# Will this change to a Trainium2 kernel pass its check?

The kernel runs 3 model parts in a row (gte, moonl, ernie) on the 8 cores of one Trainium2 chip. It is written with Tile and Bass and kept as a source tree under src/, which a build step joins into one file. The check builds it, runs it in the instruction-level simulator with the race detector on, and compares the outputs with a reference. The source before the change passes.

## The change

~~~diff
--- a/src/gte/side.py
+++ b/src/gte/side.py
@@ -60,7 +60,7 @@
     k.nc.vector.wait_ge(k.s.su, SUMS + 3)
     norms.ln_dve_sum(k, k.g.x1F[:], received(k)[:, 2], k.g.zbS[:], k.g.zS[:])
 def sums(k):
-    return k.bank.f32(6, SIDE, at=256), k.bank.f32(1, SIDE, at=256)
+    return k.bank.f32(7, SIDE, at=256), k.bank.f32(1, SIDE, at=256)
 def pe_mean(k):
     norms.ln_pe_mean(k, [(k.s.zb, 3, k.g.zbS[:])], sums(k)[0])
 def dve_center(k):
--- a/src/moonl/first.py
+++ b/src/moonl/first.py
@@ -63,38 +63,40 @@
     pe.wait_ge(s.fh, 1)
     pe.wait_ge(s.xf1, 3 * GOT)
     half(k, m.mwg, 4)
+def pe_up(k):
+    half(k, k.m.mwu, 5)
 def pe(k):
     pe, m, s = k.nc.tensor, k.m, k.s
-    half(k, m.mwu, 5)
-    side.pe_squares(k)
     pe.wait_ge(s.fa, 2)
     out = k.bank.f32(6, 8 * COLS).rearrange("p (m c) -> p m c", m=8)
     for f in range(len(HIDDEN)):
         for i in range(8):
             last = pe.matmul(out[:, i], m.mwd[:, f, i * 128 : i * 128 + 128], m.fhid[:, f, :], start=f == 0 and i == 0, stop=f == len(HIDDEN) - 1 and i == 7)
-        k.fill(1)
     last.then_inc(s.fd, 1)
-    k.fill(26)
+    side.pe_mean(k)
+    side.pe_squares(k)
+    k.fill(32)
     side.pe_rows(k)
 def act(k):
     act, m, s = k.nc.scalar, k.m, k.s
     act.preload_act_table(CFG.FUNC)
-    side.act_squares(k)
     act.wait_ge(s.fg, 1)
     act.activation(m.fact[:], k.bank.f32(4, len(HIDDEN) * COLS), CFG.FUNC).then_inc(s.fa, 1)
     act.preload_act_table_set(TABLES)
-    side.act_rstd(k)
-def dve(k):
+def dve_hidden(k):
     dve, m, s = k.nc.vector, k.m, k.s
     dve.wait_ge(s.fg, 2)
     dve.wait_ge(s.fa, 1)
     dve.tensor_tensor(m.fhid[:].rearrange("p f c -> p (f c)"), m.fact[:], k.bank.f32(5, len(HIDDEN) * COLS), op=ALU.mult).then_inc(s.fa, 1)
+def dve(k):
+    dve, m, s = k.nc.vector, k.m, k.s
     dve.wait_ge(s.fd, 1)
     dve.tensor_copy(m.fpart[:].rearrange("p b (m n) -> p b m n", m=8), down(k)).then_inc(s.fp, 1)
     for j, x in enumerate((0, 1)):
         b = SLOT.index(x)
         dve.tensor_tensor(columns(m.fu[:, j]), columns(residual(k)[:, b]), down(k)[:, b], op=ALU.add).then_inc(s.fs, 1)
     flat = lambda ap: ap.rearrange("p j n -> p (j n)")
+    side.dve_center(k)
     side.dve_out(k)
     for x in range(1, 4):
         dve.wait_ge(s.fs, x + 1)
--- a/src/moonl/oproj.py
+++ b/src/moonl/oproj.py
@@ -1,4 +1,4 @@
-from src.common import exchange, warm
+from src.common import exchange
 from src.common.consts import col
 from src.common.exchange import GOT
 from src.common.isa import ALU, cast
@@ -23,21 +23,21 @@
     for r in range(8):
         last = pe.transpose(k.bank.bf(6, 512)[:, 64 * r : 64 * r + 64], m.mixR[:, r, :], k.c.id[:64, :64])
     last.then_inc(s.mtd, 1)
-    warm.keep(k, 2, 1)
+    first.pe_gate(k)
     pe.wait_ge(s.mtd, 4)
     for j in range(8):
         for r in range(8):
             last = pe.matmul(out(k)[:, j, :], m.mwo[:, r, j * 128 : j * 128 + 128], m.mixT[:, r, :], start=r == 0, stop=r == 7)
     last.then_inc(s.op, 1)
-    first.pe_gate(k)
+    first.pe_up(k)
     rms_pe(k, 2, 2, m.sq2[:], k.bank.f32(1, 64), range(8))
-    side.pe_mean(k)
 def act(k):
     m, s = k.m, k.s
     first.act_norm(k)
     keys.act(k, keys.LATE)
     k.nc.scalar.wait_ge(s.mtd, 3)
     k.nc.scalar.copy(m.mixT[:].rearrange("p r n -> p (r n)"), k.bank.bf(6, 512)).then_inc(s.mtd, 1)
+    first.act(k)
     k.nc.scalar.wait_ge(s.rx, 2)
     rms_act(k, 2, 2, m.x2[:], m.sq2[:], m.rs2[:], k.bank.f32(1, 64), 8, k.c.eps[:, 1:2])
 def dve(k):
@@ -52,8 +52,8 @@
         dve.tensor_tensor(m.x2[:, a : b + 1], out(k)[:, a : b + 1], x(k, a, b), op=ALU.add).then_inc(s.rx, 1)
     dve.wait_ge(s.rx, 2)
     dve.tensor_tensor(m.xg2[:], m.x2[:], cast(col(k, "moonl_g_m"), 64), op=ALU.mult).then_inc(s.ng, 1)
+    first.dve_hidden(k)
     rms_dve(k, 2, 2, m.xg2[:], m.rs2[:], m.h2[:, 0])
-    side.dve_center(k)
 def pool(k):
     first.pool_send(k)
     k.nc.gpsimd.wait_ge(k.s.no, H2)
--- a/src/schedule.py
+++ b/src/schedule.py
@@ -39,9 +39,9 @@
     items += [gate(s.s_x1, 3 * SENT)] + out_w + gate_up[:3]
     items += [gate(s.s_part, 3 * SENT), gate(s.gt, 4)] + gate_up[3:] + keys[:3]
     items += [gate(s.s_lat, 4 * SENT), gate(s.up, 4)] + keys[3:] + [gate(s.mz, 1)] + down_w + e_loads.key_value_w(k)
-    items += [gate(s.vp, 4)] + values[:3] + [gate(s.s_mmix, SENT)] + e_keys.gates(gate, s, 8) + queries[:2]
-    items += [gate(s.s_h2, 3 * SENT)] + e_keys.gates(gate, s, len(e_keys.GROUPS)) + queries[2:]
-    last = [gate(s.s_f2, 4 * SENT)] + values[3:] + e_loads.out_w(k)
+    items += [gate(s.vp, 4)] + values[:3] + [gate(s.s_mmix, SENT), gate(s.fh, 1)] + e_keys.gates(gate, s, 8) + queries[:2]
+    items += e_keys.gates(gate, s, len(e_keys.GROUPS)) + queries[2:]
+    last = [gate(s.s_h2, 3 * SENT), gate(s.s_f2, 4 * SENT)] + values[3:] + e_loads.out_w(k)
     return items, last + e_loads.gate_w(k) + e_loads.up_w(k) + e_loads.down_w(k)
 def sp(k):
     nc, s = k.nc, k.s
@@ -140,7 +140,8 @@
     m_ahead.act_exp(k)
     attention.act(k, k.ma)
     m_oproj.act(k)
-    m_first.act(k)
+    g_side.act_squares(k)
+    g_side.act_rstd(k)
     e_qkv.act(k)
     m_mlp.act_up(k, (0,))
     e_attn.act(k)
~~~

## Review

The change moves the gate and up matmuls, the activation and the hidden product earlier and moves the side mean into PSUM bank 7. What do lines 1-80 of src/moonl/first.py hold before the change, and which semaphores and banks do they touch?

~~~text
$ cat -n src/moonl/first.py | sed -n '1,80p'
1	from src.common import exchange
2	from src.common.consts import col
3	from src.common.exchange import GOT
4	from src.common.isa import ALU, BF, F32, cast, spread
5	from src.common.norms import TABLES, rms_act, rms_pe
6	from src.common.stream import landed
7	from src.ernie import keys
8	from src.gte import side
9	from src.moonl.config import CFG, FIRST, HIDDEN
10	from src.moonl.inp import x
11	SLOT = (1, 0, 2, 3)
12	OWN = SLOT.index(0)
13	N = 8 * FIRST
14	COLS = len(SLOT) * FIRST
15	def normed(k):
16	    return k.m.hF[:, :, 0 : N // 2].bitcast(BF).rearrange("p b (t n) -> p b t n", t=8)
17	def residual(k):
18	    return k.m.hF[:, :, N // 2 : N // 2 + N]
19	def down(k):
20	    return k.bank.f32(6, 8 * COLS).rearrange("p (m b n) -> p b m n", m=8, b=len(SLOT))
21	def columns(ap):
22	    return ap.rearrange("p (t n) -> p t n", t=8)
23	def own(k):
24	    return columns(residual(k)[:, OWN])
25	def dve_residual(k, out):
26	    dve = k.nc.vector
27	    dve.wait_ge(k.s.fw, 5)
28	    for a, b in ((0, 6), (6, 8)):
29	        dve.tensor_tensor(own(k)[:, a:b], out[:, a:b, 0:FIRST], x(k, a, b - 1)[:, :, 0:FIRST], op=ALU.add).then_inc(k.s.fx, 1)
30	def act_norm(k):
31	    act, m, s = k.nc.scalar, k.m, k.s
32	    act.wait_ge(s.fx, 2)
33	    rms_act(k, 2, 1, own(k), columns(m.fsq[:]), m.frs[:], k.bank.f32(3, FIRST, at=480), 8, k.c.eps[:, 1:2])
34	def pe_squares(k):
35	    rms_pe(k, 2, 1, columns(k.m.fsq[:]), k.bank.f32(3, FIRST, at=480), range(8))
36	def dve_norm(k):
37	    dve, m, s = k.nc.vector, k.m, k.s
38	    dve.wait_ge(s.fx, 2)
39	    dve.tensor_tensor(columns(m.fxg[:]), own(k), cast(col(k, "moonl_g_m"), FIRST), op=ALU.mult).then_inc(s.ng, 1)
40	    dve.wait_ge(s.ng, 4)
41	    dve.wait_ge(s.nr, 4)
42	    dve.tensor_tensor(normed(k)[:, OWN], columns(m.fxg[:]), spread(m.frs[:], 1, 8), op=ALU.mult).then_inc(s.fh, 1)
43	def pool_send(k):
44	    m, s = k.m, k.s
45	    k.nc.gpsimd.wait_ge(s.fh, 1)
46	    exchange.to_die(k, [(x, m.hF[:, SLOT.index(x)], m.hF[:, OWN], s.xf1) for x in range(1, 4)], s.sent)
47	def pool_clear(k):
48	    k.nc.gpsimd.wait_ge(k.s.op, 1)
49	    k.nc.gpsimd.memset(k.m.mwd[:, 5], 0.0).then_inc(k.s.mz, 1)
50	    k.nc.gpsimd.memset(k.m.land1[:].bitcast(F32), 0.0).then_inc(k.s.mz, 1)
51	def half(k, w, b):
52	    out = k.bank.f32(b, len(HIDDEN) * COLS).rearrange("p (f b n) -> p f b n", f=len(HIDDEN), b=len(SLOT))
53	    for f, first in enumerate(HIDDEN):
54	        for t in range(8):
55	            last = k.nc.tensor.matmul(out[:, f], w[:, t, first : first + 128], normed(k)[:, :, t, :], start=t == 0, stop=t == 7)
56	    last.then_inc(k.s.fg, 1)
57	def pe_gate(k):
58	    pe, m, s = k.nc.tensor, k.m, k.s
59	    for name in ("mwg", "mwu", "mwd"):
60	        landed(k, pe, name)
61	    pe.wait_ge(s.kev_a, len(keys.ON_ACT))
62	    pe.wait_ge(s.kev_d, len(keys.ON_DVE))
63	    pe.wait_ge(s.fh, 1)
64	    pe.wait_ge(s.xf1, 3 * GOT)
65	    half(k, m.mwg, 4)
66	def pe(k):
67	    pe, m, s = k.nc.tensor, k.m, k.s
68	    half(k, m.mwu, 5)
69	    side.pe_squares(k)
70	    pe.wait_ge(s.fa, 2)
71	    out = k.bank.f32(6, 8 * COLS).rearrange("p (m c) -> p m c", m=8)
72	    for f in range(len(HIDDEN)):
73	        for i in range(8):
74	            last = pe.matmul(out[:, i], m.mwd[:, f, i * 128 : i * 128 + 128], m.fhid[:, f, :], start=f == 0 and i == 0, stop=f == len(HIDDEN) - 1 and i == 7)
75	        k.fill(1)
76	    last.then_inc(s.fd, 1)
77	    k.fill(26)
78	    side.pe_rows(k)
79	def act(k):
80	    act, m, s = k.nc.scalar, k.m, k.s
~~~

The lines show pe_gate (57-65) waiting on landed mwd, kev_a, kev_d, fh and xf1, and pool_clear (47-50) waiting for op before it raises mz, which the schedule gates ahead of down_w. Hazard A is a possible cycle: pe_gate now precedes the op increment of src/moonl/oproj.py on PE. Hazard B is side's bank 7, C the moved Act order, D the fh gate. What does oproj.py order on each engine, and where is op raised?

~~~text
$ cat -n src/moonl/oproj.py | sed -n '1,75p'
1	from src.common import exchange, warm
2	from src.common.consts import col
3	from src.common.exchange import GOT
4	from src.common.isa import ALU, cast
5	from src.common.norms import H2, rms_act, rms_dve, rms_pe
6	from src.common.stream import landed
7	from src.ernie import keys
8	from src.gte import side
9	from src.moonl import ahead, first
10	from src.moonl.inp import x
11	def out(k):
12	    return k.bank.f32(0, 512).rearrange("p (t n) -> p t n", t=8)
13	def pe(k):
14	    pe, m, s = k.nc.tensor, k.m, k.s
15	    landed(k, pe, "mwo")
16	    pe.wait_ge(s.dg, 16)
17	    pe.wait_ge(s.nm, 5)
18	    ahead.pe_out(k)
19	    keys.pe(k, keys.LATE[0:2])
20	    first.pe_squares(k)
21	    keys.pe(k, keys.LATE[2:])
22	    pe.wait_ge(s.xm, GOT)
23	    for r in range(8):
24	        last = pe.transpose(k.bank.bf(6, 512)[:, 64 * r : 64 * r + 64], m.mixR[:, r, :], k.c.id[:64, :64])
25	    last.then_inc(s.mtd, 1)
26	    warm.keep(k, 2, 1)
27	    pe.wait_ge(s.mtd, 4)
28	    for j in range(8):
29	        for r in range(8):
30	            last = pe.matmul(out(k)[:, j, :], m.mwo[:, r, j * 128 : j * 128 + 128], m.mixT[:, r, :], start=r == 0, stop=r == 7)
31	    last.then_inc(s.op, 1)
32	    first.pe_gate(k)
33	    rms_pe(k, 2, 2, m.sq2[:], k.bank.f32(1, 64), range(8))
34	    side.pe_mean(k)
35	def act(k):
36	    m, s = k.m, k.s
37	    first.act_norm(k)
38	    keys.act(k, keys.LATE)
39	    k.nc.scalar.wait_ge(s.mtd, 3)
40	    k.nc.scalar.copy(m.mixT[:].rearrange("p r n -> p (r n)"), k.bank.bf(6, 512)).then_inc(s.mtd, 1)
41	    k.nc.scalar.wait_ge(s.rx, 2)
42	    rms_act(k, 2, 2, m.x2[:], m.sq2[:], m.rs2[:], k.bank.f32(1, 64), 8, k.c.eps[:, 1:2])
43	def dve(k):
44	    dve, m, s = k.nc.vector, k.m, k.s
45	    first.dve_residual(k, ahead.out(k))
46	    keys.dve(k, keys.LATE[0:2])
47	    first.dve_norm(k)
48	    keys.dve(k, keys.LATE[2:])
49	    side.dve_total(k)
50	    dve.wait_ge(s.op, 2)
51	    for a, b in ((0, 5), (6, 7)):
52	        dve.tensor_tensor(m.x2[:, a : b + 1], out(k)[:, a : b + 1], x(k, a, b), op=ALU.add).then_inc(s.rx, 1)
53	    dve.wait_ge(s.rx, 2)
54	    dve.tensor_tensor(m.xg2[:], m.x2[:], cast(col(k, "moonl_g_m"), 64), op=ALU.mult).then_inc(s.ng, 1)
55	    rms_dve(k, 2, 2, m.xg2[:], m.rs2[:], m.h2[:, 0])
56	    side.dve_center(k)
57	def pool(k):
58	    first.pool_send(k)
59	    k.nc.gpsimd.wait_ge(k.s.no, H2)
60	    exchange.to_die(k, [(x, k.m.h2[:, x], k.m.h2[:, 0], k.s.xx2) for x in range(1, 4)], k.s.s_h2)
61	    side.pool_gain(k)
~~~

With hazard A named as a possible cycle through op, mz and the mwd landing, the complete list of the semaphore uses decides it. Where in src are s.op, s.mz and s.fh waited for, incremented or gated, and does anything else reach op before the output projection?

~~~text
$ grep -rnE '\bs\.(op|mz|fh)\b|pool_clear|pe_gate' src
src/gte/side.py:18:def pe_gate(k):
src/gte/mlp.py:23:    side.pe_gate(k)
src/gte/oproj.py:29:    last.then_inc(s.op, 1)
src/gte/oproj.py:53:    dve.wait_ge(s.op, 1)
src/ernie/mlp.py:49:    k.nc.gpsimd.wait_ge(k.s.mz, 2)
src/moonl/first.py:42:    dve.tensor_tensor(normed(k)[:, OWN], columns(m.fxg[:]), spread(m.frs[:], 1, 8), op=ALU.mult).then_inc(s.fh, 1)
src/moonl/first.py:45:    k.nc.gpsimd.wait_ge(s.fh, 1)
src/moonl/first.py:47:def pool_clear(k):
src/moonl/first.py:48:    k.nc.gpsimd.wait_ge(k.s.op, 1)
src/moonl/first.py:49:    k.nc.gpsimd.memset(k.m.mwd[:, 5], 0.0).then_inc(k.s.mz, 1)
src/moonl/first.py:50:    k.nc.gpsimd.memset(k.m.land1[:].bitcast(F32), 0.0).then_inc(k.s.mz, 1)
src/moonl/first.py:57:def pe_gate(k):
src/moonl/first.py:63:    pe.wait_ge(s.fh, 1)
src/moonl/oproj.py:31:    last.then_inc(s.op, 1)
src/moonl/oproj.py:32:    first.pe_gate(k)
src/moonl/oproj.py:50:    dve.wait_ge(s.op, 2)
src/schedule.py:41:    items += [gate(s.s_lat, 4 * SENT), gate(s.up, 4)] + keys[3:] + [gate(s.mz, 1)] + down_w + e_loads.key_value_w(k)
src/schedule.py:72:    m_first.pool_clear(k)
~~~

The cycle of hazard A also depends on the DMA queue order and on which queue carries down_w. What does src/schedule.py build as queue items around the mz gate, and which engine issues them?

~~~text
$ cat -n src/schedule.py | sed -n '1,80p'
1	from types import SimpleNamespace
2	from src.common import arena, attention, consts, params, sems, stream
3	from src.common import exchange, fill, warm
4	from src.common.exchange import FIRST_GOT, SENT
5	from src.ernie import attn as e_attn
6	from src.ernie import keys as e_keys
7	from src.ernie import loads as e_loads
8	from src.ernie import mlp as e_mlp
9	from src.ernie import oproj as e_oproj
10	from src.ernie import plan as e_plan
11	from src.ernie import qkv as e_qkv
12	from src.gte import attn as g_attn
13	from src.gte import loads as g_loads
14	from src.gte import mlp as g_mlp
15	from src.gte import oproj as g_oproj
16	from src.gte import plan as g_plan
17	from src.gte import qkv as g_qkv
18	from src.gte import rows as g_rows
19	from src.gte import side as g_side
20	from src.gte import turn as g_turn
21	from src.moonl import ahead as m_ahead
22	from src.moonl import attn as m_attn
23	from src.moonl import first as m_first
24	from src.moonl import inp as m_inp
25	from src.moonl import lift as m_lift
26	from src.moonl import loads as m_loads
27	from src.moonl import mlp as m_mlp
28	from src.moonl import oproj as m_oproj
29	from src.moonl import plan as m_plan
30	from src.moonl import proj as m_proj
31	from src.moonl import reorder as m_reorder
32	from src.moonl import rows as m_rows
33	def loads(k):
34	    s, gate = k.s, stream.gate
35	    out_w, gate_up, down_w, keys, queries, values = m_loads.out_w(k), m_loads.gate_up_w(k), m_loads.down_w(k), e_loads.keys(k), e_loads.queries(k), e_loads.values(k)
36	    m_queries = m_loads.queries(k)
37	    items = g_loads.own(k) + m_queries[:6]
38	    items += [gate(s.s_mix, 2 * SENT)] + m_queries[6:] + m_loads.latent(k)
39	    items += [gate(s.s_x1, 3 * SENT)] + out_w + gate_up[:3]
40	    items += [gate(s.s_part, 3 * SENT), gate(s.gt, 4)] + gate_up[3:] + keys[:3]
41	    items += [gate(s.s_lat, 4 * SENT), gate(s.up, 4)] + keys[3:] + [gate(s.mz, 1)] + down_w + e_loads.key_value_w(k)
42	    items += [gate(s.vp, 4)] + values[:3] + [gate(s.s_mmix, SENT)] + e_keys.gates(gate, s, 8) + queries[:2]
43	    items += [gate(s.s_h2, 3 * SENT)] + e_keys.gates(gate, s, len(e_keys.GROUPS)) + queries[2:]
44	    last = [gate(s.s_f2, 4 * SENT)] + values[3:] + e_loads.out_w(k)
45	    return items, last + e_loads.gate_w(k) + e_loads.up_w(k) + e_loads.down_w(k)
46	def sp(k):
47	    nc, s = k.nc, k.s
48	    first = g_loads.inputs(k) + g_loads.out_w(k) + g_loads.gate_w(k) + g_loads.up_w(k) + g_loads.down_w(k)
49	    sizes = []
50	    stream.issue(k, first, sizes, bound=None)
51	    k.pid = nc.sync.partition_id()
52	    rest, last = loads(k)
53	    k.at = stream.places(first + rest + last)
54	    stream.issue(k, rest, sizes)
55	    stream.issue(k, last, sizes, stream.CALM)
56	    nc.sync.wait_ge(s.rw, 3)
57	    nc.sync.wait_ge(s.l0, 2 * FIRST_GOT)
58	    nc.sync.nop().then_inc(s.done0, 1)
59	def pool(k):
60	    nc, s = k.nc, k.s
61	    consts.pool(k)
62	    g_qkv.pool_fill(k)
63	    g_turn.pool(k)
64	    g_qkv.pool(k, k.g.wkh, k.g.wk, "wk")
65	    g_qkv.pool(k, k.g.wqh, k.g.wq, "wq")
66	    exchange.hello(k)
67	    consts.pool_loads(k)
68	    attention.pool(k, k.ga)
69	    g_attn.pool(k)
70	    g_oproj.pool(k)
71	    m_reorder.pool(k)
72	    m_first.pool_clear(k)
73	    g_mlp.pool(k)
74	    m_inp.pool(k)
75	    m_proj.pool(k)
76	    m_lift.pool(k)
77	    g_rows.pool(k)
78	    g_side.pool_parts(k)
79	    attention.pool(k, k.ma)
80	    e_mlp.clear(k)
~~~

The lists show op raised to 1 by src/gte/oproj.py line 29 and to 2 by src/moonl/oproj.py line 31, so pool_clear waits on the earlier one and hazard A has no cycle through mz. The schedule engine orders decide the rest. What precedes and follows the moved functions on PE and Act in src/schedule.py?

~~~text
$ cat -n src/schedule.py | sed -n '78,157p'
78	    g_side.pool_parts(k)
79	    attention.pool(k, k.ma)
80	    e_mlp.clear(k)
81	    g_side.pool_sum(k)
82	    m_attn.pool(k)
83	    m_oproj.pool(k)
84	    m_first.pool(k)
85	    e_oproj.pool(k)
86	    m_mlp.pool(k, (0, 1, 2))
87	    m_rows.pool(k)
88	    e_mlp.pool(k)
89	    m_rows.pool_done(k)
90	    for sem, sends in ((s.s_mpart, 3), (s.s_f2, 4), (s.sent, 18)):
91	        nc.gpsimd.wait_ge(sem, sends * SENT)
92	def pe(k):
93	    k.pid_pe = k.nc.tensor.partition_id()
94	    k.nc.tensor.wait_ge(k.s.ones, 1)
95	    warm.keep(k, 6, 7)
96	    g_turn.pe(k, (0, 1, 2))
97	    g_turn.pe_biases(k)
98	    g_turn.pe_tables(k)
99	    g_qkv.pe(k, 0)
100	    g_turn.pe(k, (3, 4))
101	    g_qkv.pe(k, 1)
102	    g_qkv.pe(k, 2)
103	    g_qkv.pe_values(k)
104	    g_attn.pe(k, k.ga)
105	    g_turn.pe_own(k)
106	    params.pe(k)
107	    g_oproj.pe(k)
108	    g_mlp.pe(k)
109	    m_inp.pe(k)
110	    m_proj.pe(k)
111	    g_rows.pe(k)
112	    g_side.pe_down(k)
113	    e_keys.pe(k, e_keys.EARLY)
114	    m_lift.pe(k)
115	    m_attn.pe(k, k.ma)
116	    m_oproj.pe(k)
117	    k.fill.give(m_mlp.steps(k))
118	    m_first.pe(k)
119	    e_qkv.pe(k)
120	    e_attn.pe(k)
121	    e_oproj.pe(k)
122	    e_mlp.pe(k)
123	    m_rows.pe(k)
124	    e_mlp.pe_down(k)
125	    e_mlp.finish_pe(k)
126	def act(k):
127	    consts.act_loads(k)
128	    k.nc.scalar.preload_act_table_set("natural_log_exp_and_others")
129	    g_turn.act(k)
130	    g_qkv.act(k)
131	    attention.act(k, k.ga)
132	    g_turn.act_own(k)
133	    g_oproj.act(k)
134	    g_mlp.act(k)
135	    m_inp.act(k)
136	    m_proj.act(k)
137	    g_side.act_parts(k)
138	    e_keys.act(k, e_keys.EARLY)
139	    m_lift.act(k)
140	    m_ahead.act_exp(k)
141	    attention.act(k, k.ma)
142	    m_oproj.act(k)
143	    m_first.act(k)
144	    e_qkv.act(k)
145	    m_mlp.act_up(k, (0,))
146	    e_attn.act(k)
147	    m_mlp.act_up(k, (1, 2))
148	    e_oproj.act(k)
149	    m_mlp.act_parts(k, (0, 1, 2))
150	    e_mlp.act(k)
151	    m_rows.act(k)
152	    e_mlp.act_part(k)
153	    e_mlp.finish_act(k)
154	def dve(k):
155	    k.pid_dve = k.nc.vector.partition_id()
156	    g_turn.dve(k)
157	    g_qkv.dve(k)
~~~

Hazard B puts the side mean into PSUM bank 7, and its counts may also shift against other norms. What do the functions of src/gte/side.py wait on, increment, and read or write?

~~~text
$ cat -n src/gte/side.py | sed -n '1,80p'
1	from src.common import exchange, norms
2	from src.common.consts import col
3	from src.common.exchange import GOT
4	from src.common.isa import ALU
5	from src.gte.config import CFG, HIDDEN, SIDE
6	COLS = 4 * SIDE
7	RUN, PART, SUMS = 5, 4, 3
8	def hidden(k, bank):
9	    return k.bank.f32(bank, len(HIDDEN) * COLS)
10	def down(k):
11	    return k.bank.f32(0, 6 * COLS).rearrange("p (m x n) -> p x m n", m=6, x=4)
12	def first_half(k, w, bank, sem):
13	    out = hidden(k, bank).rearrange("p (f x n) -> p f x n", f=len(HIDDEN), x=4)
14	    for f, first in enumerate(HIDDEN):
15	        for t in range(6):
16	            last = k.nc.tensor.matmul(out[:, f], w[:, t, first : first + 128], k.g.x1S[:, :, t, :], start=t == 0, stop=t == 5)
17	    last.then_inc(sem, 1)
18	def pe_gate(k):
19	    k.nc.tensor.wait_ge(k.s.no, norms.X1S)
20	    k.nc.tensor.wait_ge(k.s.xs1, 3 * GOT)
21	    first_half(k, k.g.wg, 2, k.s.gt)
22	def pe_up(k):
23	    first_half(k, k.g.wu, 3, k.s.up)
24	def act_gate(k):
25	    k.nc.scalar.wait_ge(k.s.gt, len(CFG.GROUPS) + 1)
26	    k.nc.scalar.activation(k.g.actS[:], hidden(k, 2), CFG.FUNC).then_inc(k.s.ga, 1)
27	def dve_hidden(k):
28	    dve, g, s = k.nc.vector, k.g, k.s
29	    dve.wait_ge(s.up, len(CFG.GROUPS) + 1)
30	    dve.wait_ge(s.ga, len(CFG.GROUPS) + 1)
31	    dve.tensor_tensor(g.hidS[:].rearrange("p f n -> p (f n)"), g.actS[:], hidden(k, 3), op=ALU.mult).then_inc(s.hd, 1)
32	def pe_down(k):
33	    pe, g, s = k.nc.tensor, k.g, k.s
34	    pe.wait_ge(s.hd, len(CFG.GROUPS) + 1)
35	    out = k.bank.f32(0, 6 * COLS).rearrange("p (m c) -> p m c", m=6)
36	    for m in range(6):
37	        for f in range(6):
38	            last = pe.matmul(out[:, m], g.wd[:, f, m * 128 : m * 128 + 128], g.hidS[:, f, :], start=f == 0, stop=f == 5)
39	    last.then_inc(s.dn, 1)
40	def act_parts(k):
41	    act, g, s = k.nc.scalar, k.g, k.s
42	    act.wait_ge(s.dn, RUN)
43	    act.copy(g.partS[:].rearrange("p x (m n) -> p x m n", m=6), down(k)[:, 1:4])
44	    act.copy(g.ownS[:], down(k)[:, 0]).then_inc(s.pt, 1)
45	def pool_parts(k):
46	    g, s = k.g, k.s
47	    k.nc.gpsimd.wait_ge(s.pt, PART)
48	    exchange.to_die(k, [(x, g.psumS[:, x - 1], g.partS[:, x - 1], s.xps) for x in range(1, 4)], s.sent)
49	def received(k):
50	    return k.g.psumS[:].rearrange("p x (t n) -> p x t n", t=6)
51	def pool_sum(k):
52	    pool, g, s = k.nc.gpsimd, k.g, k.s
53	    pool.wait_ge(s.no, norms.X1F)
54	    pool.wait_ge(s.xps, 3 * GOT)
55	    for j, more in enumerate((g.ownS[:], received(k)[:, 0], received(k)[:, 1])):
56	        if j:
57	            pool.wait_ge(s.su, SUMS + j)
58	        pool.tensor_tensor(g.x1F[:], g.x1F[:], more, op=ALU.add).then_inc(s.su, 1)
59	def dve_total(k):
60	    k.nc.vector.wait_ge(k.s.su, SUMS + 3)
61	    norms.ln_dve_sum(k, k.g.x1F[:], received(k)[:, 2], k.g.zbS[:], k.g.zS[:])
62	def sums(k):
63	    return k.bank.f32(6, SIDE, at=256), k.bank.f32(1, SIDE, at=256)
64	def pe_mean(k):
65	    norms.ln_pe_mean(k, [(k.s.zb, 3, k.g.zbS[:])], sums(k)[0])
66	def dve_center(k):
67	    norms.ln_dve_center(k, 2, 3, k.g.zS[:], k.g.cS[:], sums(k)[0])
68	def act_squares(k):
69	    norms.ln_act_squares(k, 2, k.g.cS[:], k.g.sqS[:])
70	def pool_gain(k):
71	    norms.ln_pool(k, 2, 3, k.g.cS[:], k.g.xgS[:], col(k, "gte_g_m"))
72	def pe_squares(k):
73	    norms.ln_pe_squares(k, 2, 3, k.g.sqS[:], sums(k)[1])
74	def act_rstd(k):
75	    norms.ln_act_rstd(k, 2, 3, 768, k.g.rsS[:], sums(k)[1], k.c.eps[:, 0:1])
76	def dve_out(k):
77	    norms.ln_dve_out(k, 2, 3, k.g.cS[:], k.g.xgS[:], k.g.rsS[:], col(k, "gte_b_m"), ((k.g.y0S[:], slice(0, SIDE)),))
78	def turned(k):
79	    return k.bank.bf(6, 768, rows=(0, SIDE))
80	def pe_rows(k):
~~~

Hazard D and the kev waits of pe_gate depend on the ERNIE key groups, whose late part lies ahead of the moved gate product. What does src/ernie/keys.py hold: its banks, its ON_ACT and ON_DVE groups and its gates function?

~~~text
$ cat -n src/ernie/keys.py | sed -n '1,75p'
1	from src.common.stream import landed
2	GROUPS = [list(range(g, min(g + 4, 66))) for g in range(0, 66, 4)]
3	EARLY, LATE = range(8), range(8, len(GROUPS))
4	BANKS = {EARLY: (4, 5, 6, 7), LATE: (2, 4, 7, 5)}
5	ON_DVE = (0, 2, 4, 6, 9, 11, 13, 15)
6	ON_ACT = tuple(g for g in range(len(GROUPS)) if g not in ON_DVE)
7	HALF = 8
8	def where(g):
9	    part = next(x for x in BANKS if g in x)
10	    banks, i = BANKS[part], g - part[0]
11	    return banks[i % len(banks)], g - len(banks) if i >= len(banks) else None
12	def bank(k, g):
13	    return k.bank.f32(where(g)[0], 128 * len(GROUPS[g]))
14	def gates(gate, s, n):
15	    return [gate(sem, sum(g < n for g in groups)) for sem, groups in ((s.kev_d, ON_DVE), (s.kev_a, ON_ACT))]
16	def copied(k, engine, g):
17	    for sem, groups in ((k.s.kev_d, ON_DVE), (k.s.kev_a, ON_ACT)):
18	        if g in groups:
19	            engine.wait_ge(sem, groups.index(g) + 1)
20	def pe(k, part):
21	    pe, e, s = k.nc.tensor, k.e, k.s
22	    for g in part:
23	        if g == EARLY[0]:
24	            landed(k, pe, "kc")
25	            pe.wait_ge(s.lx, 1)
26	            pe.wait_ge(s.lz, 1)
27	            pe.wait_ge(s.rw, 1)
28	        if g == HALF:
29	            landed(k, pe, "kc2")
30	        copied(k, pe, where(g)[1])
31	        for x, n in enumerate(GROUPS[g]):
32	            last = pe.matmul(bank(k, g)[:, 128 * x : 128 * x + 128], e.kc[:, n // 11, n % 11, :], k.c.id[:], start=True, stop=True)
33	        last.then_inc(s.kp, 1)
34	def take(k, engine, copy, sem, groups, part):
35	    for g in part:
36	        if g in groups:
37	            engine.wait_ge(k.s.kp, g + 1)
38	            first = GROUPS[g][0]
39	            copy(k.e.kT[:, first : first + len(GROUPS[g])].rearrange("p t n -> p (t n)"), bank(k, g)).then_inc(sem, 1)
40	def act(k, part):
41	    take(k, k.nc.scalar, k.nc.scalar.copy, k.s.kev_a, ON_ACT, part)
42	def dve(k, part):
43	    take(k, k.nc.vector, k.nc.vector.tensor_copy, k.s.kev_d, ON_DVE, part)
~~~

Hazard F is that queries[2:] no longer wait for the h2 sends, so their landing place may still be read by PE or a sender. Where in src/ernie/loads.py are queries, keys and values loads defined?

~~~text
$ grep -rnE 'def |load\(|pieces\(' src/ernie/loads.py
3:def cache(k, name, dst, source):
6:    return [load(name, dst[:, 3 * j + i], src[bass.ds(core, 1), bass.ds(half, 1), i].squeeze(0).squeeze(0))
8:def keys(k):
11:def values(k):
13:def key_value_w(k):
14:    return pieces("ewk", k.e.ewk[:], by_row(k, "ernie_w_k"), 8) + pieces("ewv", k.e.ewv[:], by_row(k, "ernie_w_v"), 8)
15:def down_w(k):
16:    return pieces("ewd", k.e.ewd[:], by_row(k, "ernie_w_down"), 3)
17:def queries(k):
18:    return pieces("ewq", k.e.ewq[:], by_row(k, "ernie_w_q"), 2)
19:def out_w(k):
20:    return pieces("ewo", k.e.ewo[:], by_row(k, "ernie_w_o"), 2)
21:def gate_w(k):
22:    return pieces("ewg", k.e.ewg[:], by_row(k, "ernie_w_gate"), 4)
23:def up_w(k):
24:    return pieces("ewu", k.e.ewu[:], by_row(k, "ernie_w_up"), 4)
~~~

Hazards F and G both turn on SBUF placement: the landing place of the ERNIE queries, and the place of fact and fhid, now written earlier. src/moonl/plan.py fixes the MoonL tiles. Where are fact and fhid placed, and which tiles share their bytes?

~~~text
$ cat -n src/moonl/plan.py | sed -n '1,60p'
1	from src.common.arena import ACTS, BEYOND, END, KB, LAND, LAND_END, W1, W2, W3, stack
2	from src.common.isa import BF, F32, P
3	KEEP = stack(LAND + 16 * KB, LAND_END, ("land1", (P, 4, 1024), BF), ("latA", (P, 8, 2, 64), BF), ("krA", (96, 8, 64), BF), ("qA", (96, 8, 128), BF))
4	AHEAD = stack(KEEP["latA"][0] + 6 * KB, LAND_END, ("fmixR", (3, 8, 128), BF), ("mqF", (96, 2, 24), BF), ("fw", (24, 2, 128), BF), ("fwT", (P, 2, 24), BF), ("fmix", (24, 128), BF), ("fmixT", (P, 8, 3), BF),
5	              ("fmx", (24, 2), F32), ("frc", (24, 2), F32))
6	MLP = {**stack(W1, W2, ("mwd", (P, 6, 1024), BF)), **stack(W2, W3, ("mwg", (P, 8, 704), BF), ("mwu", (P, 8, 704), BF))}
7	OUT = stack(W3 + 34 * KB, END, ("mwo", (P, 8, 1024), BF))
8	IN = stack(W3, W3 + 34 * KB, ("wq9", (P, 9, 12, 128), BF), ("wkv", (P, 8, 288), BF), ("lift", (P, 2, 2, 128), BF), ("tab", (64, 2, 16), BF), ("tab8", (64, 2, 8, 16), BF))
9	BASE = ACTS + 1152 + 768 + 1536
10	ATT = stack(
11	    BASE, BEYOND,
12	    ("msq", (P, 6, 64), BF), ("mxg", (P, 8, 64), F32), ("mrs", (P, 64), F32), ("h", (P, 8, 64), BF), ("csT", (P, 2, 64), BF), ("qn", (P, 8, 64), BF), ("qr", (P, 2, 2, 64), BF),
13	    ("mt", (P, 4, 2, 64), F32), ("kt", (64, 4, 16), F32), ("ss", (64, 1), F32), ("junk", (64, 256), BF), ("lat", (64, 256), BF), ("kr", (64, 32), BF), ("latT", (P, 2, 64), BF),
14	    ("krT", (96, 64), BF), ("latP", (P, 2, 512), BF), ("mq", (P, 2, 512), BF), ("mk", (P, 2, 512), BF), ("mv", (P, 4, 2, 65), BF), ("mpT", (P, 2, 4, 512), BF),
15	    ("mdiag", (P, 8, 128), BF), ("mmx", (P, 8), F32), ("mrc", (P, 2, 4), F32), ("mix", (P, 4, 128), BF),
16	)
17	ACT = stack(
18	    BASE, BEYOND,
19	    ("mixR", (64, 8, 128), BF), ("x2", (P, 8, 64), F32), ("xg2", (P, 8, 64), F32), ("rs2", (P, 64), F32), ("h2", (P, 4, 8, 64), BF),
20	    ("mact", (P, 2, 512), F32), ("mhid", (P, 6, 256), BF), ("mpart", (P, 3, 512), BF), ("mrecv", (P, 3, 512), BF), ("y1T", (P, 8, 64), BF),
21	)
22	LATE = {**stack(ACT["xg2"][0], ACT["rs2"][0], ("mu", (P, 512), F32)), **stack(ACT["mact"][0], ACT["mhid"][0], ("mrows", (64, 1024), BF)),
23	        **stack(ACT["mpart"][0], ACT["mrecv"][0], ("sq2", (P, 8, 64), BF)), **stack(ACT["mrecv"][0], ACT["y1T"][0], ("mixT", (P, 8, 64), BF))}
24	FIRST = stack(BEYOND, BEYOND + 768 + 1536, ("hF", (P, 4, 36), F32), ("frecv", (P, 3, 2, 24), BF), ("fact", (P, 72), F32), ("fhid", (P, 6, 12), BF), ("fpart", (P, 4, 24), BF), ("fu", (P, 2, 24), F32))
25	FIRST_END = FIRST["fu"][0] + 192
26	FIRST_NORM = stack(FIRST["fact"][0], FIRST["fhid"][0], ("fsq", (P, 24), BF), ("fxg", (P, 24), F32), ("frs", (P, 3), F32))
27	PLAN = {**KEEP, **AHEAD, **MLP, **OUT, **IN, **ATT, **ACT, **LATE, **FIRST, **FIRST_NORM}
~~~

src/moonl/plan.py lines 24-26 put fact on fsq, fxg and frs; those are read before fh, which pe_gate line 63 waits for, so fg and fact follow. Hazard F now needs the other side: where does src/ernie/plan.py place ewq and the keys?

~~~text
$ cat -n src/ernie/plan.py | sed -n '1,21p'
1	from src.common.arena import END, KB, LAST, W0, W1, W2, W3, stack
2	from src.common.isa import BF, F32, P
3	from src.moonl import plan as moonl
4	LATER = moonl.KEEP["latA"][0]
5	KEEP = {**stack(LATER, LATER + 2 * KB, ("h2R", (24, 1024), BF)), **stack(LATER + 2 * KB, LATER + 5 * KB, ("parts", (P, 8, 192), BF)), **stack(LATER + 5 * KB, LATER + 6 * KB, ("x2A", (P, 8, 24), F32))}
6	KEYS = stack(W0, W1, ("kc", (P, 6, 11, 128), BF))
7	QUERIES = stack(W0, W0 + 22 * KB, ("ewq", (P, 8, 1024), BF), ("ewu", (P, 8, 384), BF))
8	GATE = stack(W0 + 22 * KB, W1, ("ewg", (P, 8, 384), BF))
9	CACHE = stack(W3, W3 + 34 * KB, ("kT", (P, 66, 128), BF), ("vc", (P, 6, 11, 128), BF))
10	SMALL = stack(W2 + 22 * KB, W3, ("ewk", (P, 8, 128), BF), ("ewv", (P, 8, 128), BF), ("ewd", (P, 3, 1024), BF), ("hrow", (3, 1024), BF))
11	OUT = stack(W3 + 34 * KB, END, ("ewo", (P, 8, 1024), BF))
12	PARTNER = stack(moonl.BASE, moonl.ACT["x2"][0], ("x6", (P, 2, 8, 3), BF), ("xoR", (P, 8, 3), F32))
13	ACTS = stack(
14	    moonl.FIRST_END, LAST,
15	    ("esq", (P, 2, 8, 3), BF), ("exg", (P, 2, 8, 3), F32), ("ers", (P, 6), F32), ("eh6", (P, 2, 8, 3), BF), ("qk", (P, 10, 6), F32), ("et", (P, 9, 6), F32), ("eq6", (P, 9, 6), BF),
16	    ("m1", (P, 48), F32), ("m2", (P, 48), F32), ("m3", (48, 1), F32), ("dg", (48, 48), BF), ("pT", (P, 11, 48), BF), ("pn", (P, 48), F32), ("pvn", (P, 48), F32), ("tot", (P, 48), F32),
17	    ("emix", (P, 48), BF), ("xoS", (P, 8, 3), F32), ("ex2", (P, 8, 3), F32), ("esq2", (P, 8, 3), BF), ("exg2", (P, 8, 3), F32), ("ers2", (P, 3), F32), ("eh2", (P, 8, 3), BF), ("h2A", (P, 8, 24), BF),
18	    ("eact", (P, 72), F32), ("ehid", (P, 3, 24), BF), ("epart", (P, 192), BF), ("yT", (P, 8, 24), BF),
19	)
20	ROWS = stack(moonl.ACT["mhid"][0], moonl.ACT["mpart"][0], ("erows", (24, 1024), BF))
21	PLAN = {**KEEP, **KEYS, **QUERIES, **GATE, **CACHE, **SMALL, **OUT, **PARTNER, **ACTS, **ROWS}
~~~

From the plan, kc and ewq start at W0; ewq pieces of 2 tiles hold 4096 bytes, so queries[:2] end at 8192, where key block 32 starts (256 bytes each), and queries[2:] follow gates over all groups: hazard F is closed by kev alone. Hazard E is that shared norm counters such as nr, ng and no may be reached in a different order after the moves, because the thresholds are cumulative. The exact waits of rms_dve, rms_act and ln_dve_out decide it. What do the functions of src/common/norms.py wait for?

~~~text
$ cat -n src/common/norms.py | sed -n '1,62p'
1	from src.common import warm
2	from src.common.isa import ACT, ALU, cast, spread
3	TABLES = "natural_log_exp_and_others"
4	X1M, X1S, X1, X1F, Y0, H, H2, Y0S, EH6, EH2 = range(1, 11)
5	def colsum(nc, out, ones, src, tiles, start=True, stop=True):
6	    for j, t in enumerate(tiles):
7	        last = nc.tensor.matmul(out, ones, src[:, t, :], start=start and j == 0, stop=stop and j == len(tiles) - 1)
8	    return last
9	def act_rstd(k, total, count, eps, n, rs):
10	    act, s = k.nc.scalar, k.s
11	    act.activation(rs, total, ACT.Ln, bias=eps, scale=1.0 / count).then_inc(s.nl, 1)
12	    act.wait_ge(s.nl, n + 1)
13	    act.activation(rs, rs, ACT.Exp, scale=-0.5).then_inc(s.nr, 1)
14	def ln_pe_mean(k, srcs, out):
15	    for j, (sem, count, view) in enumerate(srcs):
16	        k.nc.tensor.wait_ge(sem, count)
17	        last = colsum(k.nc, out, k.c.ones[:], view, range(view.shape[1]), j == 0, j == len(srcs) - 1)
18	    last.then_inc(k.s.ns, 1)
19	def ln_pe_squares(k, ln, rms, sq, out):
20	    k.nc.tensor.wait_ge(k.s.nq, ln + rms + 1)
21	    colsum(k.nc, out, k.c.ones[:], sq, range(sq.shape[1])).then_inc(k.s.ns, 1)
22	def ln_act_squares(k, ln, c, sq):
23	    k.nc.scalar.wait_ge(k.s.nc, ln + 1)
24	    k.nc.scalar.activation(sq, c, ACT.Square).then_inc(k.s.nq, 1)
25	def ln_act_rstd(k, ln, rms, count, rs, out, eps):
26	    k.nc.scalar.wait_ge(k.s.ns, 2 * ln + rms + 2)
27	    act_rstd(k, out, count, eps, ln + rms, rs)
28	def ln_pool(k, ln, rms, c, xg, gain):
29	    pool, s = k.nc.gpsimd, k.s
30	    pool.wait_ge(s.nc, ln + 1)
31	    pool.tensor_tensor(xg, c, cast(gain, c.shape[2]), op=ALU.mult).then_inc(s.ng, 1)
32	def ln_dve_sum(k, a, b, zb, z):
33	    k.nc.vector.tensor_tensor(zb, a, b, op=ALU.add).then_inc(k.s.zb, 1)
34	    k.nc.vector.tensor_tensor(z, a, b, op=ALU.add).then_inc(k.s.nz, 1)
35	def ln_dve_center(k, ln, rms, z, c, total):
36	    dve, s = k.nc.vector, k.s
37	    n = z.shape[1]
38	    dve.wait_ge(s.ns, 2 * ln + rms + 1)
39	    dve.wait_ge(s.nz, ln + 1)
40	    dve.scalar_tensor_tensor(c, spread(total, 1, n), -1.0 / (128 * n), z, op0=ALU.mult, op1=ALU.add).then_inc(s.nc, 1)
41	def ln_dve_out(k, ln, rms, c, xg, rs, bias, outs):
42	    dve, s = k.nc.vector, k.s
43	    dve.wait_ge(s.ng, ln + rms + 1)
44	    dve.wait_ge(s.nr, ln + rms + 1)
45	    dve.tensor_tensor(c, xg, spread(rs, 1, c.shape[1]), op=ALU.mult).then_inc(s.nt, 1)
46	    dve.wait_ge(s.nt, ln + 1)
47	    for out, cols in outs:
48	        dve.tensor_tensor(out, c[:, :, cols], cast(bias, out.shape[2]), op=ALU.add).then_inc(s.no, 1)
49	def rms_act(k, ln, rms, x, sq, rs, psum, tiles, eps):
50	    act, s = k.nc.scalar, k.s
51	    act.activation(sq, x, ACT.Square).then_inc(s.nq, 1)
52	    act.wait_ge(s.ns, 2 * ln + rms + 1)
53	    act_rstd(k, psum, 128 * tiles, eps, ln + rms, rs)
54	def rms_pe(k, ln, rms, sq, psum, tiles):
55	    nc, s = k.nc, k.s
56	    nc.tensor.wait_ge(s.nq, ln + rms + 1)
57	    colsum(nc, psum, k.c.ones[:], sq, tiles).then_inc(s.ns, 1)
58	def rms_dve(k, ln, rms, xg, rs, out):
59	    dve, s = k.nc.vector, k.s
60	    dve.wait_ge(s.ng, ln + rms + 1)
61	    dve.wait_ge(s.nr, ln + rms + 1)
62	    dve.tensor_tensor(out, xg, spread(rs, 1, xg.shape[1]), op=ALU.mult).then_inc(s.no, 1)
~~~

The lines show the side norm as ln 2 rms 3, so its mean must bring ns to 8 and its squares to 9, after the rms (2,2) at 7; the new PE order down, mean, squares keeps that. src/gte/side.py holds pe_rows, which writes bank 6 behind the down product of src/moonl/first.py, as before the change. What does pe_rows wait for, and who reads its rows?

~~~text
$ cat -n src/gte/side.py | sed -n '76,95p'
76	def dve_out(k):
77	    norms.ln_dve_out(k, 2, 3, k.g.cS[:], k.g.xgS[:], k.g.rsS[:], col(k, "gte_b_m"), ((k.g.y0S[:], slice(0, SIDE)),))
78	def turned(k):
79	    return k.bank.bf(6, 768, rows=(0, SIDE))
80	def pe_rows(k):
81	    pe, s = k.nc.tensor, k.s
82	    pe.wait_ge(s.fs, 2)
83	    pe.wait_ge(s.no, norms.Y0S)
84	    for t in range(6):
85	        last = pe.transpose(turned(k)[:, t * 128 : t * 128 + 128], k.g.y0S[:, t, :], k.c.id[:])
86	    last.then_inc(s.rwp, 1)
87	def dve_rows(k):
88	    dve, g, s = k.nc.vector, k.g, k.s
89	    dve.wait_ge(s.rwp, 2)
90	    dve.tensor_copy(g.rows[64:80], turned(k)).then_inc(s.rw, 1)
91	    dve.wait_ge(s.rw, 2)
92	    dve.tensor_copy(g.land0[:, 0, :], g.rows[:]).then_inc(s.rw, 1)
93	def pool_rows(k):
94	    k.nc.gpsimd.wait_ge(k.s.rw, 2)
95	    exchange.to_first(k, [k.g.land0[64:80, r, :] for r in range(8)], k.g.rows[64:80], k.s.l0)
~~~

pe_rows (side.py 82-83) waits fs 2 and no Y0S, so bank 6 is free. Open: exchange.py and attn.pool were not read. Does the changed kernel pass the check?

## Verdict

1. The change moves gate, up, activation and hidden product earlier, and side mean, squares and centre behind the down product.
2. Cycle through mwd, the weightiest risk: pe_gate now precedes the second op increment, and mwd waits for mz. pool_clear needs op 1, which gte/oproj.py 29 raises; no cycle.
3. PE to Act to DVE: fg 1 precedes the mtd 4 wait, Act copies mixT before waiting for fg, and DVE raises rx before the hidden product; no cycle.
4. Banks: pe_gate waits for all kev copies (first.py 61-62), freeing 4, 5 and 7 of the late keys. Bank 6 is guarded by fs 2 and Y0S (side.py 82-83).
5. Counts: ns stays 7, 8, 9; nq 5, 6; nc 3; ng 5, 6; nr 5, 6; no 7, 8, in the old order. Pool waits at nc 3, which needs nothing behind it on Pool.
6. fact lies on fsq, fxg and frs, finished before fh, which PE awaits before fg.
7. queries[:2] fill 8192 bytes at W0, key blocks 0-31, covered by gates(8); queries[2:] follow all kev gates, so s_h2 did not guard them.
8. Open: exchange.py was not read; likely harmless.

Forecast: passes.

## The check

~~~text
tile_stack_gte_moonl_ernie.py: 47 modules, 2211 lines
Relative error of output 0 in the simulator: 3.686e-03
Relative error of output 1 in the simulator: 6.474e-03
Relative error of output 2 in the simulator: 8.240e-03
1 passed
~~~

## What the pass rests on

The run printed 1 passed and errors of 3.686e-03, 6.474e-03 and 8.240e-03, so it answers that the changed kernel passes. The gate product now follows the mixR transposes directly, with its bank 4 freed by key copies. keys.py puts late groups 9 and 13 in bank 4, both copied by DVE. Does the kernel still pass without the kev_d wait in pe_gate?

The wait on kev_d in pe_gate guards the last DVE copies of the late key groups. Group 13 lies in bank 4 and group 15 in bank 5 (keys.py lines 3-11). keys.pe waits for groups 9 and 11 before those two, so counts 5 and 6 are covered and 7 and 8 are not. The fh increment precedes keys.dve(LATE[2:]) on DVE and gives no order. Without this wait the gate product may overwrite bank 4 while DVE still copies group 13, likely a data race.

~~~diff
--- a/src/moonl/first.py
+++ b/src/moonl/first.py
@@ -59,7 +59,6 @@
     for name in ("mwg", "mwu", "mwd"):
         landed(k, pe, name)
     pe.wait_ge(s.kev_a, len(keys.ON_ACT))
-    pe.wait_ge(s.kev_d, len(keys.ON_DVE))
     pe.wait_ge(s.fh, 1)
     pe.wait_ge(s.xf1, 3 * GOT)
     half(k, m.mwg, 4)
~~~

Data race: the race detector likely raises RaceCondition on PSUM bank 4, between the gate matmuls on PE and the DVE copy of key group 13, since nothing else orders them.

~~~text
tile_stack_gte_moonl_ernie.py: 47 modules, 2210 lines
E   concourse.bass_interp.WorkerRaceCondition: Worker process crashed during simulation: 6 (exit code 1), 8 (exit code 1)
E   Worker 6 raised bass_rust.PsumBankConflict: PSUM bank conflict (core 5): PE WRITE(banks) and the earlier DVE READ(banks) both use PSUM bank 4, partitions 0-31, and nothing orders them: the earlier instruction is DVE instruction #138 and engine PE is only synchronized with DVE instructions through #137. Two engines may not access one 2048-byte PSUM bank within the same 32-partition quadrant at the same time, reads included and whether or not their bytes overlap (here partitions 0-127 on DVE and 0-127 on PE): the bank is one single-ported RAM per partition and the hardware does not arbitrate. On trn2 the NEFF runs to completion and NRT reports TRAINIUM_NC_ERROR_TYPE_PSUM_COLLISION (NRT_EXEC_COMPLETED_WITH_ERR, code 1004), a colliding read can return corrupted data and a colliding Activation or DVE write is mostly dropped; measured for every pairing of a PE write, an Activation read or write and a DVE read or write in one block, clean across quadrants and across banks. Order the two with a semaphore wait, or put them on different banks. (neuron-cc's scheduler fences such pairs, in a
E   Prior Instruction I-10594 : DVE TensorCopy wait:S[kp]>=14 out=[dt.bfloat16@timed_kernel/kT_250_set+6656:[[8448, 128], [1, 512]]] in=[dt.float32@banks_set+2048:[[4096, 128], [1, 512]]]  update:S[kev_d]++1 layer=timed_kernel
E   Current Instruction I-9088 :  PE Matmult wait:S[xf1]>=48 out=[dt.float32@banks_set+2048:[[4096, 128], [1, 12]]] in=[dt.bfloat16@timed_kernel/hF_234_set:[[288, 128], [72, 4], [1, 3]], dt.bfloat16@timed_kernel/mwg_188_set:[[5632, 128], [1, 128]]] start_tensor_calc=True stop_tensor_calc=False tile_size=(128, 128) tile_position=(0, 0)  layer=timed_kernel
E   Prior READ AP: PhysicalAccessPattern(ap=[[4096, 128], [1, 512]], offset=2048, dtype=dt.float32, dynamic_ap_info=None, memref='banks', memsetref='banks_set', shape_register=None, bass_ap=None)
E   Current WRITE AP: PhysicalAccessPattern(ap=[[4096, 128], [1, 12]], offset=2048, dtype=dt.float32, dynamic_ap_info=None, memref='banks', memsetref='banks_set', shape_register=None, bass_ap=None)
E   Prior Instruction Traceback:
E     File "test_sim_stack_gte_moonl_ernie.py", line 1161, in test_tile_stack_gte_moonl_ernie
E       _rtest()
E     File "test_sim_stack_gte_moonl_ernie.py", line 867, in test_tile_stack_gte_moonl_ernie
E       _ret = tile_stack_gte_moonl_ernie_kernel(tc, ins, outs)
E     File "src/main.py:6, in tile_stack_gte_moonl_ernie_kernel
E       schedule__run(tc, ins, outs)
E     File "src/schedule.py:202, in schedule__run
E       program(k)
E     File "src/schedule.py:171, in schedule__dve
E       moonl_oproj__dve(k)
E     File "src/moonl/oproj.py:48, in moonl_oproj__dve
E       ernie_keys__dve(k, ernie_keys__LATE[2:])
E     File "src/ernie/keys.py:43, in ernie_keys__dve
E       ernie_keys__take(k, k.nc.vector, k.nc.vector.tensor_copy, k.s.kev_d, ernie_keys__ON_DVE, part)
E     File "src/ernie/keys.py:39, in ernie_keys__take
E       copy(k.e.kT[:, first : first + len(ernie_keys__GROUPS[g])].rearrange("p t n -> p (t n)"), ernie_keys__bank(k, g)).then_inc(sem, 1)
E   Current Instruction Traceback:
E     File "test_sim_stack_gte_moonl_ernie.py", line 1161, in test_tile_stack_gte_moonl_ernie
E       _rtest()
E     File "test_sim_stack_gte_moonl_ernie.py", line 867, in test_tile_stack_gte_moonl_ernie
E       _ret = tile_stack_gte_moonl_ernie_kernel(tc, ins, outs)
E     File "src/main.py:6, in tile_stack_gte_moonl_ernie_kernel
E       schedule__run(tc, ins, outs)
E     File "src/schedule.py:202, in schedule__run
E       program(k)
E     File "src/schedule.py:116, in schedule__pe
E       moonl_oproj__pe(k)
E     File "src/moonl/oproj.py:26, in moonl_oproj__pe
E       moonl_first__pe_gate(k)
E     File "src/moonl/first.py:64, in moonl_first__pe_gate
E       moonl_first__half(k, m.mwg, 4)
E     File "src/moonl/first.py:55, in moonl_first__half
E       last = k.nc.tensor.matmul(out[:, f], w[:, t, first : first + 128], moonl_first__normed(k)[:, :, t, :], start=t == 0, stop=t == 7)
E   (The other workers' errors are in this exception's `raised`, and on stderr.)
1 failed
~~~

## Why

In src/moonl/oproj.py the change puts pe_gate ahead of the wait for mtd 4 and of the second op increment. No cycle follows through mwd: pool_clear waits for op 1, which src/gte/oproj.py line 29 raises. The gate product writes PSUM bank 4, where keys.py puts late groups 9 and 13, both copied by DVE and counted by kev_d. With the kev_d wait removed from pe_gate, worker 6 raised PsumBankConflict between the gate matmul and the DVE copy waiting for kp 14, group 13. The runs do not isolate the op order, the side mean in bank 7 or the queue gates.

To carry away: the gate product into bank 4 held with pe_gate's kev_d wait, before and after the move, and failed without it in the changed kernel.

Read before the verdict: src/moonl/first.py:1-80, src/moonl/oproj.py:1-75, src/schedule.py:1-80, src/schedule.py:78-157, src/gte/side.py:1-80, src/ernie/keys.py:1-75, src/moonl/plan.py:1-60, src/ernie/plan.py:1-21, src/common/norms.py:1-62, src/gte/side.py:76-95.
